# Will this change to a Trainium2 kernel pass its check?

The kernel runs 3 model parts in a row (whispd, granmoe, helium) on the 8 cores of one Trainium2 chip. It is written with Tile and Bass and kept as a source tree under src/, which a build step joins into one file. The check builds it, runs it in the instruction-level simulator with the race detector on, and compares the outputs with a reference. The source before the change passes.

## The change

~~~diff
--- a/src/schedule.py
+++ b/src/schedule.py
@@ -5,9 +5,10 @@
 from src.common.exchange import opened
 from src.common.stream import Gate
 from src.granmoe import config as gconfig, enter as genter, experts, loads as gloads, plan as gplan, result as gresult, select
-from src.helium import attn, config as hconfig, enter as henter, loads as hloads, out, past, plan as hplan, qkv as hqkv, rope
-from src.whispd import config as wconfig, cross_attn, enter, ffn, loads as wloads, masks, memory, out_proj, plan, qkv, result, self_attn
+from src.helium import attn, config as hconfig, enter as henter, loads as hloads, out as hout, past, plan as hplan, qkv as hqkv, rope
+from src.whispd import config as wconfig, cross_attn, enter, ffn, loads as wloads, masks, memory, plan, qkv, result, self_attn
 from src.whispd.config import LOW
+from src.whispd.out_proj import Out
 STAGES = ["w_in", "w_qkv", "w_self", "w_mix1", "w_out1", "w_cq", "w_cross", "w_mix2", "w_out2", "w_up", "w_down", "w_sum",
           "g_in", "g_exp", "g_mix", "h_in", "h_qkv", "h_attn", "h_mix", "h_out", "end"]
 GROUPS = [*wconfig.VECTORS, *hconfig.VECTORS]
@@ -25,7 +26,6 @@
     yield from hloads.trig(k)
     yield from gloads.loads(k, "g0 [mix2] u0 d0 g1 u1 [low] d1 g2 u2 d2 g3 u3 d3")
     yield from hloads.past(k, "k")
-    yield Gate("tokens")
     yield from hloads.weights(k, "qkv")
     yield from hloads.past(k, "v")
     yield from hloads.weights(k, "o")
@@ -43,6 +43,7 @@
     masks.run(k)
     qkv.clear_queries(k, "q")
     g.memset(k["kB"][64:, :], 0.0)
+    g.memset(k["quarters"][:], ffn.QUARTER)
     qkv.set_ones(k, k["v1"])
     g.memset(k["pT1"][:, :, 96:], 0.0)
     qkv.set_ones(k, k["cv0"])
@@ -58,7 +59,6 @@
         self_attn.run(k, bg)
         k.stage("w_mix1")
         x.gather("mix1", k["mix1"][:], "R p a t -> S p R a t")
-    enter.residual(k)
 def cross_attention(k, bg, pair, keys, values):
     bg.step(6)
     pair.to_pair(*keys, memory.ENGINES, 0)
@@ -71,7 +71,8 @@
         bg.drain()
         pair.to_pair(*values, memory.ENGINES, 1)
     k.stage("w_out1")
-    out_proj.run(k, "rx1", "woA", "woB", "xb1", "x_1", "h2", "h2T", "whispd_g_c", "whispd_b_c", fill)
+    out = Out(k, "bo_row")
+    out.run("rx1", "woA", "woB", enter.own_rows(k), "x_1", "h2", "h2T", "whispd_g_c", "whispd_b_c", fill)
     with opened(k, k["rx2"][:]) as x:
         k.stage("w_cq")
         cross_attn.queries(k)
@@ -80,14 +81,13 @@
         pair.pair_sent("values", values[0], memory.ENGINES, 1)
         k.stage("w_mix2")
         x.gather("mix2", k["mix2"][:], "R p a t -> S p R a t")
-    cross_attn.residual(k)
-    ffn.residual(k)
     warm.run(k, 14, 6)
 def feed_forward(k):
     with opened(k, k["rx3"][:]) as x:
         k.stage("w_out2")
+        out = Out(k, "bco_row")
         gelu = lambda: k.nc.scalar.preload_act_table(ACT.Gelu_apprx_tanh)
-        out_proj.run(k, "rx2", "wcoA", "wcoB", "xb2", "x_2", "h3", "h3T", "whispd_g_m", "whispd_b_m", lambda: warm.run(k, 12, 6), gelu)
+        out.run("rx2", "wcoA", "wcoB", k["x_1"], "x_2", "h3", "h3T", "whispd_g_m", "whispd_b_m", lambda: warm.run(k, 12, 6), gelu)
         k.stage("w_up")
         ffn.up(k)
         k.nc.scalar.preload_act_table_set(norms.TABLES)
@@ -150,9 +150,9 @@
     warm.run(k, 10, 1)
     with opened(k, k["rx9"][:]) as x:
         k.stage("h_out")
-        out.run(k)
+        hout.run(k)
         x.gather("out", k["hy"][:], "R b c -> S b R c")
-    out.store(k)
+    hout.store(k)
 def run(k):
     with k.tc.manual_schedule(engines={EngineType.PE, EngineType.Activation, EngineType.DVE, EngineType.Pool}):
         setup(k)
--- a/src/whispd/cross_attn.py
+++ b/src/whispd/cross_attn.py
@@ -1,10 +1,8 @@
 from src.common import softmax
-from src.common.dt import ALU, F32, XY
+from src.common.dt import F32, XY
 from src.whispd.config import COLS, HALF, SCALE
 from src.whispd.mix import divide, turn
 from src.whispd.qkv import V, project, split_queries
-def residual(k):
-    k.nc.gpsimd.tensor_tensor(k["xb2"][:], k["x_1"][:], k["bco_row"][:], ALU.add)
 def queries(k):
     for j, (cols, rows) in enumerate(((slice(0, 128), 128), (slice(128, COLS), 64))):
         ps = k.banks.tile(j, (rows, HALF), F32, "cq_ps")
@@ -43,7 +41,7 @@
         for i in range(4 * n, 4 * n + 4):
             k.nc.tensor.matmul(self.pv[:, h, :], k["pT2"][:, 12 * h + i, :], k[f"cv{i // 6}"][:, i % 6, h, :], start=i == 0, stop=i == 11)
         if n == 2:
-            divide(k, k["mixn2"], self.pv[:, h, :], h, k["bcv_row"])
+            divide(k, k["mixn2"], self.pv[:, h, :], h, k["bv_all"][:, 1, :])
 ORDER = "s00 s01 s10 w00 w01 w02 s11 m00 m01 m02 s20 w10 w11 w12 s21 m10 m11 m12 w20 w21 w22 m20 m21 m22"
 def run(k):
     heads = Heads(k)
--- a/src/whispd/enter.py
+++ b/src/whispd/enter.py
@@ -30,7 +30,6 @@
     for i in range(2):
         norms.scale(k, h[:, i, :], x[:, i, :], mv[:, i, :], rstd[:, i:i + 1])
     turn(k, [h[:, i, :] for i in range(2)], k["h1T"], "whispd_g_a", "whispd_b_a", (0, 1), HALF)
-def residual(k):
-    own = k["x2"][:, bass.ds(k.ids.pool % 2, 1), :].rearrange("p o d -> p (o d)")
-    k.nc.gpsimd.tensor_tensor(k["xb1"][:], own, k["bo_row"][:], ALU.add)
+def own_rows(k):
+    return k["x2"][:, bass.ds(k.ids.dve % 2, 1), :].rearrange("p o d -> p (o d)")
 
--- a/src/whispd/ffn.py
+++ b/src/whispd/ffn.py
@@ -2,19 +2,17 @@
 from src.common.gemm import chain
 from src.whispd.config import GROUPS, HALF, KT
 QUARTER = 1 / GROUPS
-def residual(k):
-    k.nc.gpsimd.tensor_scalar(k["bdown_row"][:], k["bdown_row"][:], QUARTER, None, ALU.mult)
 def up(k):
     nc = k.nc
     for m in range(KT):
         ps = k.banks.tile(m, (128, HALF), F32, "up_ps")
         chain(k, ps[:], ((k["wup"][:, c, m * 128:(m + 1) * 128], k["h3T"][:, c, :]) for c in range(KT)))
         nc.scalar.activation(k["hidT"][:, m, :], ps[:], ACT.Gelu_apprx_tanh, bias=k.vec.col("whispd_b_up", m))
-    nc.vector.scalar_tensor_tensor(k["xb3"][:], k["x_2"][:], QUARTER, k["bdown_row"][:], ALU.mult, ALU.add)
 def down(k):
     for n in range(2):
         cols = slice(n * 384, (n + 1) * 384)
         ps = k.banks.tile(6 + n, (HALF, 384), F32, "down_ps")
-        chain(k, ps[:], ((k["hidT"][:, m, :], k["wdown"][:, m, cols]) for m in range(KT)))
-        k.nc.vector.tensor_tensor(k["part"][:, cols], ps[:], k["xb3"][:, cols], ALU.add)
+        k.nc.tensor.matmul(ps[:], k["quarters"][:], k["bdown_row"][:, cols], start=True, stop=False)
+        chain(k, ps[:], ((k["hidT"][:, m, :], k["wdown"][:, m, cols]) for m in range(KT)), first=False)
+        k.nc.vector.scalar_tensor_tensor(k["part"][:, cols], k["x_2"][:, cols], QUARTER, ps[:], ALU.mult, ALU.add)
 
--- a/src/whispd/loads.py
+++ b/src/whispd/loads.py
@@ -5,8 +5,8 @@
     return w[:, :].rearrange("(p c) n -> p c n", c=KT)
 def rows(w):
     return w[:, :].rearrange("(k p) n -> p k n", p=128)
-def row(k, name, parts=128):
-    return Load(f"b{name}_row", k.ins[f"whispd_b_{name}"][:].partition_broadcast(parts))
+def row(k, name):
+    return Load(f"b{name}_row", k.ins[f"whispd_b_{name}"][:].rearrange("(r c) -> r c", r=1))
 def heads(w):
     w = w[:, :].rearrange("(g j) n -> j g n", j=COLS)
     return w[:128], w[128:]
@@ -22,22 +22,22 @@
     yield Load("wk", wide(w["k"]))
     yield from vectors.loads(k, qk)
     yield Load("wv", wide(w["v"]))
-    yield row(k, "v", HALF)
+    yield row(k, "v")
     yield Load("mem0", mem[:, :3, :])
     yield Load("wck", wide(w["ck"]))
     yield Load("mem1", mem[:, 3:, :])
-    yield row(k, "o", HALF)
+    yield row(k, "o")
     yield Load("wcv", wide(w["cv"]))
-    yield row(k, "cv", HALF)
+    yield row(k, "cv")
     for part, src in zip("AB", heads(w["o"])):
         yield Load(f"wo{part}", src)
     yield from vectors.loads(k, later)
     yield Load("wcq", rows(w["cq"]))
 def second(k):
-    yield row(k, "co", HALF)
+    yield row(k, "co")
     for part, src in zip("AB", heads(k.ins["whispd_w_co"])):
         yield from pieces(f"wco{part}", src)
-    yield row(k, "down", HALF)
+    yield row(k, "down")
     for n in ("up", "down"):
         yield from pieces(f"w{n}", rows(k.ins[f"whispd_w_{n}"]))
 
--- a/src/whispd/out_proj.py
+++ b/src/whispd/out_proj.py
@@ -3,24 +3,31 @@
 from src.common.consts import eps
 from src.common.dt import ALU, F32
 from src.common.gemm import chain
-from src.whispd.config import D, GROUPS, HALF, LN_EPS
+from src.whispd.config import GROUPS, HALF, LN_EPS
 from src.whispd.enter import turn
-def run(k, rx, wA, wB, residual, x, h, hT, gain, bias, fill, normed=lambda: None):
-    mine = k[rx][:].rearrange("p (g h) a t -> p h g a t", h=2)[:, bass.ds(k.ids.pe % 2, 1), :, :, :]
-    mine = mine.rearrange("p o g a t -> p (o g) a t")
-    stats = k.small.tile([HALF, 2, 6], F32, name=f"st_{x}")
-    mv = k.small.tile([HALF, 2], F32, name=f"mv_{x}")
-    rstd = k.small.tile([HALF, 1], F32, name=f"rs_{x}")
-    for n in range(2):
-        cols = slice(n * 384, (n + 1) * 384)
-        ps = k.banks.tile(n, (HALF, 384), F32, "o_ps")
-        pairs = [(mine[:, g, 0, :], k[wA][:, g, cols]) for g in range(GROUPS)]
-        pairs += [(mine[0:64, g, 1, :], k[wB][:, g, cols]) for g in range(GROUPS)]
-        chain(k, ps[:], pairs)
-        k.nc.vector.tensor_tensor(k[x][:, cols], ps[:], k[residual][:, cols], ALU.add)
-        norms.row_stats(k, k[x][:, cols], 1, stats, n)
-    norms.center(k, k[h][:], k[x][:], stats[:], mv[:], rstd[:], eps(k, LN_EPS, HALF))
-    normed()
-    fill()
-    turn(k, [k[h]], k[hT], gain, bias, (2, 3), HALF, "c")
+class Out:
+    def __init__(self, k, bias):
+        self.k, self.ps = k, []
+        for n in range(2):
+            ps = k.banks.tile(n, (HALF, 384), F32, "o_ps")
+            k.nc.tensor.matmul(ps[:], k["ones"][0:1, :HALF], k[bias][:, n * 384:(n + 1) * 384], start=True, stop=False)
+            self.ps.append(ps)
+    def run(self, rx, wA, wB, residual, x, h, hT, gain, bias, fill, normed=lambda: None):
+        k = self.k
+        mine = k[rx][:].rearrange("p (g h) a t -> p h g a t", h=2)[:, bass.ds(k.ids.pe % 2, 1), :, :, :]
+        mine = mine.rearrange("p o g a t -> p (o g) a t")
+        stats = k.small.tile([HALF, 2, 6], F32, name=f"st_{x}")
+        mv = k.small.tile([HALF, 2], F32, name=f"mv_{x}")
+        rstd = k.small.tile([HALF, 1], F32, name=f"rs_{x}")
+        for n, ps in enumerate(self.ps):
+            cols = slice(n * 384, (n + 1) * 384)
+            pairs = [(mine[:, g, 0, :], k[wA][:, g, cols]) for g in range(GROUPS)]
+            pairs += [(mine[0:64, g, 1, :], k[wB][:, g, cols]) for g in range(GROUPS)]
+            chain(k, ps[:], pairs, first=False)
+            k.nc.vector.tensor_tensor(k[x][:, cols], ps[:], residual[:, cols], ALU.add)
+            norms.row_stats(k, k[x][:, cols], 1, stats, n)
+        norms.center(k, k[h][:], k[x][:], stats[:], mv[:], rstd[:], eps(k, LN_EPS, HALF))
+        normed()
+        fill()
+        turn(k, [k[h]], k[hT], gain, bias, (2, 3), HALF, "c")
 
--- a/src/whispd/plan.py
+++ b/src/whispd/plan.py
@@ -2,11 +2,12 @@
 from src.common.dt import BF16, F32
 from src.whispd.config import COLS, D, E, HALF, HEADS, KT, LOW, S
 BUFS = [
-    Buf("x2", (HALF, 2, D), BF16, "w_in", "w_mix1"),
+    Buf("x2", (HALF, 2, D), BF16, "w_in", "w_out1"),
     Buf("h1", (HALF, 2, D), BF16, "w_in", "w_qkv"),
     Buf("h1T", (128, KT, 2 * HALF), BF16, "w_in", "w_qkv"),
     *[Buf(n, (128, KT, COLS), BF16, "w_in", "w_qkv") for n in ("wq", "wk", "wv")],
-    Buf("bv_row", (HALF, COLS), BF16, "w_in", "w_self"),
+    Buf("bv_row", (1, COLS), BF16, "w_in", "w_self"),
+    Buf("bv_all", (HALF, 2, COLS), F32, "w_self", "w_cross"),
     *[Buf(f"q{h}", (128, HALF), BF16, "w_in", "w_self") for h in range(3)],
     Buf("kA", (128, 2 * HALF), BF16, "w_qkv", "w_self"),
     Buf("kB", (128, 2 * HALF), BF16, "w_in", "w_self"),
@@ -19,13 +20,13 @@
     Buf("rx1", (128, 8, 2, HALF), BF16, "w_in", "w_out1"),
     Buf("woA", (128, 4, D), BF16, "w_in", "w_out1"),
     Buf("woB", (64, 4, D), BF16, "w_in", "w_out1"),
-    *[Buf(n, (HALF, D), BF16, "w_in", "w_up") for n in ("bo_row", "bco_row", "bdown_row")],
-    Buf("xb1", (HALF, D), F32, "w_in", "w_out1"),
-    Buf("x_1", (HALF, D), F32, "w_out1", "w_mix2"),
+    *[Buf(n, (1, D), BF16, "w_in", "w_down") for n in ("bo_row", "bco_row", "bdown_row")],
+    Buf("quarters", (1, HALF), BF16, "w_in", "w_down"),
+    Buf("x_1", (HALF, D), F32, "w_out1", "w_out2"),
     Buf("h2", (HALF, D), BF16, "w_out1", "w_out1"),
     Buf("h2T", (128, KT, HALF), BF16, "w_out1", "w_cq"),
     *[Buf(n, (128, KT, COLS), BF16, "w_in", {"wcq": "w_cq", "wck": "w_out1", "wcv": "w_cross"}[n]) for n in ("wcq", "wck", "wcv")],
-    Buf("bcv_row", (HALF, COLS), BF16, "w_in", "w_cross"),
+    Buf("bcv_row", (1, COLS), BF16, "w_in", "w_self"),
     *[Buf(f"mem{i}", (128, 3, D), BF16, "w_in", "w_mix1") for i in range(2)],
     Buf("memT", (128, KT, S // 2), BF16, "w_in", "w_cross"),
     Buf("wck2", (128, KT, 128), BF16, "w_in", "w_out1"),
@@ -40,11 +41,9 @@
     Buf("rx2", (128, 8, 2, HALF), BF16, "w_in", "w_out2"),
     Buf("wcoA", (128, 4, D), BF16, "w_in", "w_out2"),
     Buf("wcoB", (64, 4, D), BF16, "w_in", "w_out2"),
-    Buf("xb2", (HALF, D), F32, "w_mix2", "w_out2"),
-    Buf("x_2", (HALF, D), F32, "w_out2", "w_up"),
+    Buf("x_2", (HALF, D), F32, "w_out2", "w_down"),
     Buf("h3", (HALF, D), BF16, "w_out2", "w_out2"),
     Buf("h3T", (128, KT, HALF), BF16, "w_out2", "w_up"),
-    Buf("xb3", (HALF, D), F32, "w_up", "w_down"),
     Buf("wup", (128, KT, D), BF16, "w_in", "w_up"),
     Buf("wdown", (128, KT, D), BF16, "w_in", "w_down"),
     Buf("hidT", (128, KT, HALF), BF16, "w_up", "w_down"),
--- a/src/whispd/self_attn.py
+++ b/src/whispd/self_attn.py
@@ -1,6 +1,6 @@
 from src.common import softmax, warm
 from src.common.dt import F32
-from src.whispd.config import HALF, SCALE
+from src.whispd.config import COLS, HALF, SCALE
 from src.whispd.mix import divide, turn
 from src.whispd.qkv import V
 def keys(k, h):
@@ -22,11 +22,17 @@
     pv = k.banks.tile(bank, (128, V), F32, "pv1_ps")
     for i in range(2):
         k.nc.tensor.matmul(pv[:], k["pT1"][:, 2 * h + i, :], k["v1"][:, i, h, :], start=i == 0, stop=i == 1)
-    divide(k, k["mixn1"], pv, h, k["bv_row"])
+    divide(k, k["mixn1"], pv, h, k["bv_all"][:, 0, :])
+def value_biases(k, bank):
+    ps = k.banks.tile(bank, (HALF, 2, COLS), F32, "bv_ps")
+    for i, name in enumerate(("bv_row", "bcv_row")):
+        k.nc.tensor.matmul(ps[:, i, :], k["ones"][0:1, :HALF], k[name][:], start=True, stop=True)
+    k.nc.scalar.copy(k["bv_all"][:], ps[:])
 def run(k, bg):
     mx = k.small.tile([HALF, 3], F32, name="max1")
     for h in range(3):
         scores(k, h, mx)
+    value_biases(k, 3)
     bg.step(2)
     weights(k, 0)
     weights(k, 1)
~~~

## Review

The change removes residual tiles, shortens bias rows to one partition, opens groups in two PSUM banks before either is joined and deletes a Gate named tokens. The order of stages decides most lifetimes. In what order does src/schedule.py issue the stages up to feed_forward, and where does the tokens Gate stand?

~~~text
$ cat -n src/schedule.py | sed -n '1,80p'
1	from concourse.mybir import EngineType
2	from src.common import consts, ids, norms, stream, vectors, warm
3	from src.common.background import Background
4	from src.common.dt import ACT
5	from src.common.exchange import opened
6	from src.common.stream import Gate
7	from src.granmoe import config as gconfig, enter as genter, experts, loads as gloads, plan as gplan, result as gresult, select
8	from src.helium import attn, config as hconfig, enter as henter, loads as hloads, out, past, plan as hplan, qkv as hqkv, rope
9	from src.whispd import config as wconfig, cross_attn, enter, ffn, loads as wloads, masks, memory, out_proj, plan, qkv, result, self_attn
10	from src.whispd.config import LOW
11	STAGES = ["w_in", "w_qkv", "w_self", "w_mix1", "w_out1", "w_cq", "w_cross", "w_mix2", "w_out2", "w_up", "w_down", "w_sum",
12	          "g_in", "g_exp", "g_mix", "h_in", "h_qkv", "h_attn", "h_mix", "h_out", "end"]
13	GROUPS = [*wconfig.VECTORS, *hconfig.VECTORS]
14	SHARDS = {**wconfig.SHARDS, **gconfig.SHARDS, **hconfig.SHARDS}
15	def bufs():
16	    small = [*consts.bufs("w_in", "end"), *ids.bufs("w_in", "end"), *vectors.bufs(GROUPS, "w_in", "h_in")]
17	    return [*small, *plan.BUFS, *gplan.BUFS, *hplan.BUFS]
18	def loads(k):
19	    yield from wloads.loads(k)
20	    yield Gate("keys")
21	    yield from wloads.second(k)
22	    for group in hconfig.VECTORS:
23	        yield from vectors.loads(k, group)
24	    yield from gloads.gates(k)
25	    yield from hloads.trig(k)
26	    yield from gloads.loads(k, "g0 [mix2] u0 d0 g1 u1 [low] d1 g2 u2 d2 g3 u3 d3")
27	    yield from hloads.past(k, "k")
28	    yield Gate("tokens")
29	    yield from hloads.weights(k, "qkv")
30	    yield from hloads.past(k, "v")
31	    yield from hloads.weights(k, "o")
32	def setup(k):
33	    k.ids = ids.Ids(k.nc)
34	    k.vec = vectors.Vectors(k, GROUPS)
35	    k.stream = stream.Stream(k, loads(k))
36	    k.stage("w_in")
37	    k.nc.scalar.preload_act_table_set(norms.TABLES)
38	    consts.make(k)
39	    ids.load(k)
40	    k.vec.widen(wconfig.VECTORS[0])
41	def late_setup(k):
42	    g = k.nc.gpsimd
43	    masks.run(k)
44	    qkv.clear_queries(k, "q")
45	    g.memset(k["kB"][64:, :], 0.0)
46	    qkv.set_ones(k, k["v1"])
47	    g.memset(k["pT1"][:, :, 96:], 0.0)
48	    qkv.set_ones(k, k["cv0"])
49	    for m in ("mix1", "mix2"):
50	        g.memset(k[m][64:, 1, :], 0.0)
51	    memory.twice(k)
52	def self_attention(k, bg):
53	    with opened(k, k["rx1"][:]) as x:
54	        late_setup(k)
55	        k.stage("w_qkv")
56	        qkv.run(k)
57	        k.stage("w_self")
58	        self_attn.run(k, bg)
59	        k.stage("w_mix1")
60	        x.gather("mix1", k["mix1"][:], "R p a t -> S p R a t")
61	    enter.residual(k)
62	def cross_attention(k, bg, pair, keys, values):
63	    bg.step(6)
64	    pair.to_pair(*keys, memory.ENGINES, 0)
65	    k.vec.widen(wconfig.VECTORS[2], 6)
66	    warm.run(k, 4, 6)
67	    pair.pair_sent("keys", keys[0], memory.ENGINES, 0)
68	    qkv.clear_queries(k, "cq")
69	    k.nc.gpsimd.memset(k["pT2"][:, :, 96:], 0.0)
70	    def fill():
71	        bg.drain()
72	        pair.to_pair(*values, memory.ENGINES, 1)
73	    k.stage("w_out1")
74	    out_proj.run(k, "rx1", "woA", "woB", "xb1", "x_1", "h2", "h2T", "whispd_g_c", "whispd_b_c", fill)
75	    with opened(k, k["rx2"][:]) as x:
76	        k.stage("w_cq")
77	        cross_attn.queries(k)
78	        k.stage("w_cross")
79	        cross_attn.run(k)
80	        pair.pair_sent("values", values[0], memory.ENGINES, 1)
~~~

Self attention, cross_attention and out_proj follow one another there, and Gate tokens stands at line 28 between the key past and the qkv weights. What do the lines of src/schedule.py from 80 on issue, and how are feed_forward and the later models entered?

~~~text
$ cat -n src/schedule.py | sed -n '80,159p'
80	        pair.pair_sent("values", values[0], memory.ENGINES, 1)
81	        k.stage("w_mix2")
82	        x.gather("mix2", k["mix2"][:], "R p a t -> S p R a t")
83	    cross_attn.residual(k)
84	    ffn.residual(k)
85	    warm.run(k, 14, 6)
86	def feed_forward(k):
87	    with opened(k, k["rx3"][:]) as x:
88	        k.stage("w_out2")
89	        gelu = lambda: k.nc.scalar.preload_act_table(ACT.Gelu_apprx_tanh)
90	        out_proj.run(k, "rx2", "wcoA", "wcoB", "xb2", "x_2", "h3", "h3T", "whispd_g_m", "whispd_b_m", lambda: warm.run(k, 12, 6), gelu)
91	        k.stage("w_up")
92	        ffn.up(k)
93	        k.nc.scalar.preload_act_table_set(norms.TABLES)
94	        k.stage("w_down")
95	        ffn.down(k)
96	        k.stage("w_sum")
97	        x.gather("low", k["part"][:LOW, :], "R p d -> S p R d")
98	    with opened(k, k["rx3b"][:], stream="side") as x:
99	        x.gather("high", k["part"][LOW:, :], "R p d -> S p R d")
100	    select.run(k)
101	    k.vec.widen(hconfig.VECTORS[0], 0)
102	    rope.make(k, 1)
103	    warm.run(k, 16, 2)
104	def whispd(k):
105	    bg = Background(memory.units(k))
106	    keys, values = ([part(k, j) for j in range(2)] for part in (memory.key_parts, memory.value_parts))
107	    with opened(k, *keys[1], *values[1], stream="pair", sends=2) as pair:
108	        warm.run(k, 3, 7)
109	        found = enter.stats(k)
110	        k.stream.advance()
111	        enter.run(k, *found)
112	        k.vec.widen(wconfig.VECTORS[1], 4)
113	        pair.meet()
114	    self_attention(k, bg)
115	    cross_attention(k, bg, pair, keys, values)
116	    feed_forward(k)
117	def granmoe(k):
118	    with opened(k, k["rx5"][:]) as x:
119	        k.stage("g_in")
120	        genter.run(k, (6, 7))
121	        k.stage("g_exp")
122	        experts.run(k, lambda: genter.token_norms(k, 4))
123	        k.stage("g_mix")
124	        gresult.tokens(k, hconfig.ROWS, 0)
125	        x.gather("tokens", k["y5"][:].rearrange("p c t -> p (c t)"), "R p n -> S p R n", hold=True)
126	    with opened(k, k["rx6"][:], stream="side") as x:
127	        x.scatter("parts", k["yb"][:], "R (S t) d -> S (R t) d")
128	    k.nc.scalar.preload_act_table_set(norms.TABLES)
129	    past.zeros(k)
130	    past.run(k)
131	    result.high(k, 1)
132	    result.rows(k, 2)
133	    genter.own_rows(k, 3)
134	def helium(k):
135	    with opened(k, k["rx7"][:], stream="side") as x:
136	        k.stage("h_in")
137	        henter.run(k)
138	        henter.token_norms(k)
139	        k.stage("h_qkv")
140	        hqkv.run(k)
141	        gresult.rows(k, 6)
142	        x.gather("rows", k["y16"][:], "R t d -> S (R t) d")
143	    with opened(k, k["rx8"][:]) as x:
144	        k.stage("h_attn")
145	        attn.run(k)
146	        k.stage("h_mix")
147	        x.gather("heads", k["hmix"][:], "R p n -> S p R n")
148	    gresult.store(k)
149	    henter.natural(k)
150	    warm.run(k, 10, 1)
151	    with opened(k, k["rx9"][:]) as x:
152	        k.stage("h_out")
153	        out.run(k)
154	        x.gather("out", k["hy"][:], "R b c -> S b R c")
155	    out.store(k)
156	def run(k):
157	    with k.tc.manual_schedule(engines={EngineType.PE, EngineType.Activation, EngineType.DVE, EngineType.Pool}):
158	        setup(k)
159	        whispd(k)
~~~

The same results leave the meaning of Gate open, since the change deletes one. How does src/common/stream.py treat a Gate, and what starts and orders the loads?

~~~text
$ cat -n src/common/stream.py | sed -n '1,44p'
1	from typing import NamedTuple
2	from src.common import order
3	RING = 24
4	class Load(NamedTuple):
5	    buf: str
6	    src: object
7	    part: object = slice(None)
8	def pieces(buf, src, width=256):
9	    for at in range(0, src.shape[2], width):
10	        cols = slice(at, at + width)
11	        yield Load(buf, src[:, :, cols], (slice(None), slice(None), cols))
12	class Gate(NamedTuple):
13	    mark: str
14	class Stream:
15	    def __init__(self, k, loads):
16	        self.k, self.loads, self.next, self.count = k, list(loads), 0, 0
17	        self.held = None
18	        self.sems = [k.tc.alloc_semaphore(f"load{i}") for i in range(RING)]
19	    def advance(self):
20	        k = self.k
21	        while self.next < len(self.loads):
22	            one = self.loads[self.next]
23	            if isinstance(one, Gate):
24	                if one.mark not in k.marks:
25	                    return
26	                self.held = k.marks[one.mark]
27	                self.next += 1
28	                continue
29	            if not k.arena.open(one.buf):
30	                return
31	            first = self.next
32	            while self.next < len(self.loads) and getattr(self.loads[self.next], "buf", None) == one.buf:
33	                self.next += 1
34	            self.issue(self.loads[first:self.next])
35	    def issue(self, parts):
36	        k, sem = self.k, self.sems[self.count % RING]
37	        self.count += 1
38	        tile = k[parts[0].buf]
39	        with k.tc.tile_critical(name=f"load_{parts[0].buf}", done={(sem, 16 * len(parts)): [tile[:]]}) as section:
40	            for one in parts:
41	                k.nc.sync.dma_start(out=tile[one.part], in_=one.src).then_inc(sem, 16)
42	        if self.held is not None:
43	            order.after(k, section, self.held, "loads wait for the exchange")
44	            self.held = None
~~~

A Gate blocks the stream until its mark is set and makes the next load wait for it, and a load is issued only once arena.open is true for its buffer. How does src/common/arena.py place tiles, and when does open become true?

~~~text
$ cat -n src/common/arena.py | sed -n '1,43p'
1	from typing import NamedTuple
2	from src.common.dt import nbytes
3	LIMIT = 200 * 1024
4	STEP = 64
5	class Buf(NamedTuple):
6	    name: str
7	    shape: tuple
8	    dtype: object
9	    first: str
10	    last: str
11	def lay_out(bufs, stages):
12	    at = {s: i for i, s in enumerate(stages)}
13	    span = {b.name: (at[b.first], at[b.last], -(-nbytes(b.shape, b.dtype) // STEP) * STEP) for b in bufs}
14	    assert len(span) == len(bufs), "two buffers of one name"
15	    placed, offsets = [], {}
16	    for b in sorted(bufs, key=lambda b: (span[b.name][0] - span[b.name][1], -span[b.name][2])):
17	        first, last, size = span[b.name]
18	        assert first <= last, b
19	        busy = sorted((o, o + n) for o, n, f, l in placed if f <= last and first <= l)
20	        o = 0
21	        for lo, hi in busy:
22	            if o + size <= lo:
23	                break
24	            o = max(o, hi)
25	        placed.append((o, size, first, last))
26	        offsets[b.name] = o
27	    top = max(o + n for o, n, _, _ in placed)
28	    assert top <= LIMIT, f"SBUF plan takes {top} of {LIMIT} bytes"
29	    return offsets, top
30	class Arena:
31	    def __init__(self, pool, bufs, stages):
32	        self.pool, self.bufs, self.tiles = pool, {b.name: b for b in bufs}, {}
33	        self.at = {s: i for i, s in enumerate(stages)}
34	        self.now = 0
35	        self.offsets, self.top = lay_out(bufs, stages)
36	    def open(self, name):
37	        return self.at[self.bufs[name].first] <= self.now
38	    def __getitem__(self, name):
39	        b = self.bufs[name]
40	        assert self.at[b.first] <= self.now <= self.at[b.last], f"{name} is used outside its stages ({b.first} to {b.last})"
41	        if name not in self.tiles:
42	            self.tiles[name] = self.pool.tile(list(b.shape), b.dtype, name=name, offset=self.offsets[name])
43	        return self.tiles[name]
~~~

The earlier lines leave open how PSUM banks are shared, and the change opens groups in two of them before either is joined. Which bank numbers and which readers does src/whispd/memory.py use, whose units are issued before and after the new accumulation of out_proj?

~~~text
$ cat -n src/whispd/memory.py | sed -n '1,49p'
1	from src.common import transpose
2	from src.common.dt import ACT, BF16, F32
3	from src.common.gemm import chain
4	from src.whispd.config import COLS, E, KT
5	TILES = 6
6	RING = (4, 5, 6, 7)
7	def turn(k, i, bank):
8	    t = k.banks.tile(bank, (128, KT, 128), BF16, "memT_ps")
9	    transpose.blocks(k, t, k[f"mem{i // 3}"][:, i % 3, :], range(KT), 128)
10	    out = k["memT"][:, :, i * 128:(i + 1) * 128]
11	    (k.nc.scalar.copy if i < 4 else k.nc.vector.tensor_copy)(out, t[:])
12	def keys(k, n, part, bank):
13	    cols = slice(n * 384, (n + 1) * 384)
14	    ps = k.banks.tile(bank, (128, 384), F32, "ck_ps")
15	    if part == 0:
16	        chain(k, ps[:], ((k["wck"][:, c, 0:128], k["memT"][:, c, cols]) for c in range(KT)))
17	        k.nc.scalar.activation(k["ckA0"][:, cols], ps[:], ACT.Identity, bias=k.vec.col("whispd_b_ck"))
18	    else:
19	        chain(k, ps[:], ((k["wck2"][:, c, :], k["memT"][:, c, cols]) for c in range(KT)))
20	        k.nc.scalar.activation(k["ckB0"][:, cols], ps[:], ACT.Identity, bias=k["bck2"][:])
21	def twice(k):
22	    for j in range(2):
23	        k.nc.gpsimd.tensor_copy(k["wck2"][:, :, 64 * j:64 * j + 64], k["wck"][:, :, 128:COLS])
24	    k.nc.gpsimd.tensor_copy(k["bck2"][0:64, :], k.vec.col("whispd_b_ck", 1, 64))
25	    k.nc.gpsimd.tensor_copy(k["bck2"][64:128, :], k.vec.col("whispd_b_ck", 1, 64))
26	def values(k, i, bank):
27	    ps = k.banks.tile(bank, (128, COLS), F32, "cv_ps")
28	    chain(k, ps[:], ((k["memT"][:, c, i * 128:(i + 1) * 128], k["wcv"][:, c, :]) for c in range(KT)))
29	    k.nc.scalar.copy(k["cv0"][:, i, :, :E], ps[:].rearrange("p (h e) -> p h e", e=E))
30	def units(k):
31	    ring = 0
32	    for n in range(2):
33	        for i in range(3 * n, 3 * n + 3):
34	            turn(k, i, RING[ring % 4])
35	            ring += 1
36	            yield
37	        for part in range(2):
38	            keys(k, n, part, RING[ring % 4])
39	            ring += 1
40	            yield
41	    for i in range(TILES):
42	        values(k, i, RING[ring % 4])
43	        ring += 1
44	        yield
45	ENGINES = (0x00FF, 0xFF00)
46	def key_parts(k, j):
47	    return [k[f"ck{n}{j}"][:] for n in "AB"]
48	def value_parts(k, j):
49	    return [k[f"cv{j}"][:, s, :, :] for s in (slice(0, 3), slice(3, 6))]
~~~

Tile lifetimes depend on src/whispd/plan.py, whose entries the change shortens and lengthens. Which buffers share which stages, including mix1, mix2, part, pT1, pT2 and the receive tiles?

~~~text
$ cat -n src/whispd/plan.py | sed -n '1,57p'
1	from src.common.arena import Buf
2	from src.common.dt import BF16, F32
3	from src.whispd.config import COLS, D, E, HALF, HEADS, KT, LOW, S
4	BUFS = [
5	    Buf("x2", (HALF, 2, D), BF16, "w_in", "w_mix1"),
6	    Buf("h1", (HALF, 2, D), BF16, "w_in", "w_qkv"),
7	    Buf("h1T", (128, KT, 2 * HALF), BF16, "w_in", "w_qkv"),
8	    *[Buf(n, (128, KT, COLS), BF16, "w_in", "w_qkv") for n in ("wq", "wk", "wv")],
9	    Buf("bv_row", (HALF, COLS), BF16, "w_in", "w_self"),
10	    *[Buf(f"q{h}", (128, HALF), BF16, "w_in", "w_self") for h in range(3)],
11	    Buf("kA", (128, 2 * HALF), BF16, "w_qkv", "w_self"),
12	    Buf("kB", (128, 2 * HALF), BF16, "w_in", "w_self"),
13	    Buf("v1", (HALF, 2, HEADS, E + 1), BF16, "w_in", "w_self"),
14	    *[Buf(n, (HALF, 2, HALF), BF16, "w_in", "w_self") for n in ("mask", "maskT")],
15	    Buf("diag1", (HALF, 3, HALF), BF16, "w_self", "w_self"),
16	    Buf("pT1", (HALF, 6, 128), BF16, "w_in", "w_self"),
17	    Buf("mixn1", (HALF, COLS), BF16, "w_self", "w_self"),
18	    Buf("mix1", (128, 2, HALF), BF16, "w_in", "w_mix1"),
19	    Buf("rx1", (128, 8, 2, HALF), BF16, "w_in", "w_out1"),
20	    Buf("woA", (128, 4, D), BF16, "w_in", "w_out1"),
21	    Buf("woB", (64, 4, D), BF16, "w_in", "w_out1"),
22	    *[Buf(n, (HALF, D), BF16, "w_in", "w_up") for n in ("bo_row", "bco_row", "bdown_row")],
23	    Buf("xb1", (HALF, D), F32, "w_in", "w_out1"),
24	    Buf("x_1", (HALF, D), F32, "w_out1", "w_mix2"),
25	    Buf("h2", (HALF, D), BF16, "w_out1", "w_out1"),
26	    Buf("h2T", (128, KT, HALF), BF16, "w_out1", "w_cq"),
27	    *[Buf(n, (128, KT, COLS), BF16, "w_in", {"wcq": "w_cq", "wck": "w_out1", "wcv": "w_cross"}[n]) for n in ("wcq", "wck", "wcv")],
28	    Buf("bcv_row", (HALF, COLS), BF16, "w_in", "w_cross"),
29	    *[Buf(f"mem{i}", (128, 3, D), BF16, "w_in", "w_mix1") for i in range(2)],
30	    Buf("memT", (128, KT, S // 2), BF16, "w_in", "w_cross"),
31	    Buf("wck2", (128, KT, 128), BF16, "w_in", "w_out1"),
32	    Buf("bck2", (128, 1), F32, "w_in", "w_out1"),
33	    *[Buf(f"{n}{i}", (128, S // 2), BF16, "w_in", "w_cross") for n in ("ckA", "ckB") for i in range(2)],
34	    *[Buf(f"cv{i}", (128, 6, HEADS, E + 1), BF16, "w_in", "w_cross") for i in range(2)],
35	    *[Buf(f"cq{h}", (128, HALF), BF16, "w_in", "w_cross") for h in range(3)],
36	    Buf("diag2", (HALF, 3, HALF), BF16, "w_cross", "w_cross"),
37	    Buf("pT2", (128, 36, 128), BF16, "w_mix1", "w_cross"),
38	    Buf("mixn2", (HALF, COLS), BF16, "w_cross", "w_cross"),
39	    Buf("mix2", (128, 2, HALF), BF16, "w_in", "w_mix2"),
40	    Buf("rx2", (128, 8, 2, HALF), BF16, "w_in", "w_out2"),
41	    Buf("wcoA", (128, 4, D), BF16, "w_in", "w_out2"),
42	    Buf("wcoB", (64, 4, D), BF16, "w_in", "w_out2"),
43	    Buf("xb2", (HALF, D), F32, "w_mix2", "w_out2"),
44	    Buf("x_2", (HALF, D), F32, "w_out2", "w_up"),
45	    Buf("h3", (HALF, D), BF16, "w_out2", "w_out2"),
46	    Buf("h3T", (128, KT, HALF), BF16, "w_out2", "w_up"),
47	    Buf("xb3", (HALF, D), F32, "w_up", "w_down"),
48	    Buf("wup", (128, KT, D), BF16, "w_in", "w_up"),
49	    Buf("wdown", (128, KT, D), BF16, "w_in", "w_down"),
50	    Buf("hidT", (128, KT, HALF), BF16, "w_up", "w_down"),
51	    Buf("part", (HALF, D), BF16, "w_in", "w_sum"),
52	    Buf("y0Tb", (128, KT, 64), BF16, "g_mix", "g_mix"),
53	    Buf("y0", (128, D), BF16, "g_mix", "g_mix"),
54	    Buf("y0b", (64, D), BF16, "g_mix", "g_mix"),
55	    Buf("rx3", (LOW, 8, D), BF16, "w_mix2", "g_in"),
56	    Buf("rx3b", (HALF - LOW, 8, D), BF16, "w_mix2", "g_mix"),
57	]
~~~

Those lines showed the banks memory.py rotates, 4 to 7, and the old lifetimes. The stream reuses 24 semaphores, so a load and the load 24 issues later use the same one. The helium vector groups take load semaphores in src/schedule.py lines 22 and 23. How many loads does one group make in src/common/vectors.py, and how does widen read them?

~~~text
$ cat -n src/common/vectors.py | sed -n '1,67p'
1	from typing import NamedTuple
2	from src.common.arena import Buf
3	from src.common.dt import BF16, F32, P
4	from src.common.stream import Load
5	class Vec(NamedTuple):
6	    name: str
7	    size: int
8	    major: str = "p"
9	    @property
10	    def tiles(self):
11	        return -(-self.size // P)
12	class Group(NamedTuple):
13	    name: str
14	    vecs: tuple
15	    @property
16	    def major(self):
17	        return self.vecs[0].major
18	    @property
19	    def columns(self):
20	        return sum(v.tiles for v in self.vecs)
21	    @property
22	    def staged(self):
23	        if self.major == "p":
24	            return (P, self.columns)
25	        return (self.columns, P) if self.major == "c" else (len(self.vecs), self.vecs[0].size)
26	def bufs(groups, first, last):
27	    for g in groups:
28	        yield Buf(g.name + "_b", g.staged, BF16, first, last)
29	        yield Buf(g.name, (P, g.columns), F32, first, last)
30	def loads(k, group):
31	    at = 0
32	    for i, v in enumerate(group.vecs):
33	        src = k.ins[v.name]
34	        if v.major == "p":
35	            yield Load(group.name + "_b", src[:].rearrange("(p c) -> p c", p=P), (slice(None), slice(at, at + v.tiles)))
36	        elif v.major == "c":
37	            yield Load(group.name + "_b", src[:].rearrange("(r c) -> r c", c=P), slice(at, at + v.tiles))
38	        else:
39	            yield Load(group.name + "_b", src[:].rearrange("(r c) -> r c", r=1), slice(i, i + 1))
40	        at += v.tiles
41	class Vectors:
42	    def __init__(self, k, groups):
43	        self.k, self.at = k, {}
44	        for g in groups:
45	            at = 0
46	            for i, v in enumerate(g.vecs):
47	                self.at[v.name] = (g.name, i, len(g.vecs)) if g.major == "r" else (g.name, at, 1)
48	                at += v.tiles
49	    def widen(self, group, bank=None):
50	        nc, b, out = self.k.nc, self.k[group.name + "_b"], self.k[group.name]
51	        if group.major == "p":
52	            nc.gpsimd.tensor_copy(out[:], b[:])
53	            return
54	        n, width = b.shape
55	        ident = self.k["ident"][:n, :n]
56	        t = self.k.banks.tile(bank, (P, group.columns), BF16, "vec_t")
57	        for c in range(-(-width // P)):
58	            w = min(P, width - c * P)
59	            nc.tensor.transpose(t[:w, c * n:(c + 1) * n], b[:, c * P:c * P + w], ident)
60	            nc.vector.tensor_copy(out[:w, c * n:(c + 1) * n], t[:w, c * n:(c + 1) * n])
61	    def col(self, name, i=0, rows=P):
62	        group, at, step = self.at[name]
63	        return self.k[group][:rows, at + i * step:at + i * step + 1]
64	    def cols(self, name, lo, hi):
65	        group, at, step = self.at[name]
66	        assert step == 1
67	        return self.k[group][:, at + lo:at + hi]
~~~

The whispd part of the stream is needed for the same count. What is the order of loads in the whole of src/whispd/loads.py?

~~~text
$ cat -n src/whispd/loads.py | sed -n '1,42p'
1	from src.common import vectors
2	from src.common.stream import Gate, Load, pieces
3	from src.whispd.config import COLS, HALF, KT, LOW, VECTORS
4	def wide(w):
5	    return w[:, :].rearrange("(p c) n -> p c n", c=KT)
6	def rows(w):
7	    return w[:, :].rearrange("(k p) n -> p k n", p=128)
8	def row(k, name, parts=128):
9	    return Load(f"b{name}_row", k.ins[f"whispd_b_{name}"][:].partition_broadcast(parts))
10	def heads(w):
11	    w = w[:, :].rearrange("(g j) n -> j g n", j=COLS)
12	    return w[:128], w[128:]
13	def loads(k):
14	    w = {n: k.ins[f"whispd_w_{n}"] for n in ("q", "k", "v", "o", "cq", "ck", "cv")}
15	    x, mem = k.ins["whispd_x"], rows(k.ins["whispd_mem"])
16	    inward, qk, later = VECTORS
17	    yield Load("x2", x[:2 * LOW, :].rearrange("(i t) d -> t i d", i=2), slice(0, LOW))
18	    yield Load("x2", x[2 * LOW:, :].rearrange("(i t) d -> t i d", i=2), slice(LOW, HALF))
19	    yield from vectors.loads(k, inward)
20	    yield Load("wq", wide(w["q"]))
21	    yield Gate("x")
22	    yield Load("wk", wide(w["k"]))
23	    yield from vectors.loads(k, qk)
24	    yield Load("wv", wide(w["v"]))
25	    yield row(k, "v", HALF)
26	    yield Load("mem0", mem[:, :3, :])
27	    yield Load("wck", wide(w["ck"]))
28	    yield Load("mem1", mem[:, 3:, :])
29	    yield row(k, "o", HALF)
30	    yield Load("wcv", wide(w["cv"]))
31	    yield row(k, "cv", HALF)
32	    for part, src in zip("AB", heads(w["o"])):
33	        yield Load(f"wo{part}", src)
34	    yield from vectors.loads(k, later)
35	    yield Load("wcq", rows(w["cq"]))
36	def second(k):
37	    yield row(k, "co", HALF)
38	    for part, src in zip("AB", heads(k.ins["whispd_w_co"])):
39	        yield from pieces(f"wco{part}", src)
40	    yield row(k, "down", HALF)
41	    for n in ("up", "down"):
42	        yield from pieces(f"w{n}", rows(k.ins[f"whispd_w_{n}"]))
~~~

The later models need lifetimes, because the deleted gate concerns their weights. In which stages do the helium weight and past buffers open and close in src/helium/plan.py?

~~~text
$ cat -n src/helium/plan.py | sed -n '1,39p'
1	from src.common.arena import Buf
2	from src.common.dt import BF16, F32
3	from src.helium.config import B, D, DT, E, G, N, OUT, PAST, UNIQUE
4	BUFS = [
5	    Buf("hwq", (128, DT, G * E), BF16, "g_in", "h_qkv"),
6	    Buf("hwk", (128, DT, E), BF16, "g_in", "h_qkv"),
7	    Buf("hwv", (128, DT, E), BF16, "g_in", "h_qkv"),
8	    Buf("hwo", (128, DT, OUT), BF16, "g_in", "h_out"),
9	    Buf("kpast", (PAST, B, E), BF16, "g_in", "g_mix"),
10	    Buf("vpast", (PAST, B, E), BF16, "g_in", "h_attn"),
11	    Buf("kT", (E, B, PAST), BF16, "g_mix", "h_attn"),
12	    Buf("trig", (2, 64), BF16, "w_in", "g_exp"),
13	    Buf("trig2", (2, 128), BF16, "w_sum", "w_sum"),
14	    Buf("trig_col", (128, 2), F32, "w_sum", "w_sum"),
15	    Buf("swap", (128, 128), F32, "w_sum", "w_sum"),
16	    Buf("turn", (128, 128), F32, "w_sum", "h_qkv"),
17	    Buf("ones_f", (128, 128), F32, "w_sum", "h_attn"),
18	    Buf("hx", (128, UNIQUE, B), BF16, "h_in", "h_out"),
19	    Buf("hxg", (128, DT, N), BF16, "h_in", "h_qkv"),
20	    Buf("hsq", (128, UNIQUE, B), BF16, "h_in", "h_in"),
21	    Buf("hxn", (B, UNIQUE, 128), BF16, "h_in", "h_out"),
22	    Buf("hrstd", (128, N), F32, "h_in", "h_qkv"),
23	    Buf("hrow", (N, 1), F32, "h_in", "h_qkv"),
24	    Buf("hq_f", (E, N), F32, "h_qkv", "h_qkv"),
25	    Buf("hk_f", (E, N), F32, "h_qkv", "h_qkv"),
26	    Buf("hq", (E, N), BF16, "h_qkv", "h_attn"),
27	    Buf("hk", (E, N), BF16, "h_qkv", "h_attn"),
28	    Buf("hv", (N, E), BF16, "h_qkv", "h_attn"),
29	    Buf("qmask", (E, 25 * N), BF16, "g_mix", "h_attn"),
30	    Buf("hprod", (E, N), F32, "h_attn", "h_attn"),
31	    Buf("hdiag", (N, N), BF16, "h_attn", "h_attn"),
32	    Buf("hnew", (N, N), BF16, "h_attn", "h_attn"),
33	    Buf("hp", (PAST, N), BF16, "h_attn", "h_attn"),
34	    Buf("hinv", (E, N), F32, "h_attn", "h_attn"),
35	    Buf("hmix", (E, N), BF16, "h_attn", "h_mix"),
36	    Buf("rx8", (E, 8, N), BF16, "g_exp", "h_out"),
37	    Buf("hy", (B, OUT), BF16, "h_out", "end"),
38	    Buf("rx9", (B, 8, OUT), BF16, "g_exp", "end"),
39	]
~~~

The new bias tile needs its readers. Which lines of src/whispd/self_attn.py use banks 0 to 3, and what precedes and follows the proposed value_biases after the scores loop at line 29?

~~~text
$ cat -n src/whispd/self_attn.py | sed -n '1,40p'
1	from src.common import softmax, warm
2	from src.common.dt import F32
3	from src.whispd.config import HALF, SCALE
4	from src.whispd.mix import divide, turn
5	from src.whispd.qkv import V
6	def keys(k, h):
7	    return k["kB" if h == 2 else "kA"]
8	def scores(k, h, mx):
9	    ps = k.banks.tile(h, (HALF, 2 * HALF), F32, "s1_ps")
10	    k.nc.tensor.matmul(ps[:], k["ident"][:HALF, :HALF], k["mask"][:].rearrange("p i t -> p (i t)"), start=True, stop=False)
11	    k.nc.tensor.matmul(ps[:], k[f"q{h}"][:], keys(k, h)[:], start=False, stop=True)
12	    softmax.row_max(k, mx[:, h:h + 1], ps[:])
13	    softmax.neg_diag(k, k["diag1"][:, h, :], mx[:, h:h + 1], HALF)
14	def weights(k, h):
15	    st = k.banks.tile(h, (HALF, 2, HALF), F32, "st1_ps")
16	    k.nc.tensor.matmul(st[:], k["ident"][:HALF, :HALF], k["maskT"][:], start=True, stop=False)
17	    softmax.shift(k, st[:], k["diag1"][:, h:h + 1, :].to_broadcast([HALF, 2, HALF]), HALF, start=False)
18	    for i in range(2):
19	        k.nc.tensor.matmul(st[:, i, :], keys(k, h)[:, i * HALF:(i + 1) * HALF], k[f"q{h}"][:], start=False, stop=i == 1)
20	    softmax.exp(k, k["pT1"][:, 2 * h:2 * h + 2, :HALF], st[:], SCALE)
21	def mix(k, h, bank):
22	    pv = k.banks.tile(bank, (128, V), F32, "pv1_ps")
23	    for i in range(2):
24	        k.nc.tensor.matmul(pv[:], k["pT1"][:, 2 * h + i, :], k["v1"][:, i, h, :], start=i == 0, stop=i == 1)
25	    divide(k, k["mixn1"], pv, h, k["bv_row"])
26	def run(k, bg):
27	    mx = k.small.tile([HALF, 3], F32, name="max1")
28	    for h in range(3):
29	        scores(k, h, mx)
30	    bg.step(2)
31	    weights(k, 0)
32	    weights(k, 1)
33	    bg.step()
34	    mix(k, 0, 3)
35	    weights(k, 2)
36	    mix(k, 1, 0)
37	    bg.step()
38	    mix(k, 2, 1)
39	    warm.run(k, 2, 4)
40	    turn(k, k["mix1"], k["mixn1"], (3, 2))
~~~

The load count needs helium's number of vector groups. What does src/helium/config.py set?

~~~text
$ grep -rnE . src/helium/config.py
1:from src.common.ids import SPLIT8
2:from src.common.vectors import Group, Vec
3:B, D, E, PAST = 24, 2048, 128, 128
4:G = 2
5:N = B * G
6:DT = D // 128
7:UNIQUE = 8
8:OUT = D // 8
9:EPS = 1e-06
10:SCALE = 0.088388348
11:ROWS = slice(1, 48, 2)
12:SHARDS = {f"helium_w_{n}": (None, SPLIT8) for n in "qkvo"}
13:SHARDS |= {f"helium_{n}_past": (None, SPLIT8, None, None) for n in "kv"}
14:VECTORS = [Group("vec_gh", (Vec("granmoe_g_m", 1024, "c"), Vec("helium_g_a", D, "c")))]
~~~

The vec groups number four, so the stream makes 44 loads. Which engine does row_stats use, does chain honour first, and which lines take ids.dve, ids.pe or ids.pool?

~~~text
$ grep -rnE 'ids\.(dve|pe|pool)|start=.*first|bn_stats|import .*\bALU\b|def (chain|row_stats|after|behind)|add_dep|zip\(|start=True|desync|SYNC,|QUEUE,' src
src/common/ids.py:18:    k.nc.gpsimd.dma_start(out=k["place"][:], in_=table[bass.ds(k.ids.pool, 1), :].partition_broadcast(P))
src/common/warm.py:5:        k.nc.tensor.matmul(ps[:], k["zeros"][:, :128], k["zeros"][:], start=True, stop=True)
src/common/gemm.py:1:def chain(k, out, pairs, first=True, last=True):
src/common/gemm.py:4:        one = k.nc.tensor.matmul(out, lhsT, rhs, start=first and i == 0, stop=last and i == len(pairs) - 1)
src/common/order.py:6:def after(k, one, earlier, reason):
src/common/order.py:7:    k.tc.add_manual_dep(ins_of(one), ins_of(earlier).name, SYNC, reason=reason)
src/common/order.py:8:def behind(k, one, earlier, reason):
src/common/order.py:9:    k.tc.add_manual_dep(ins_of(one), ins_of(earlier).name, QUEUE, reason=reason)
src/common/consts.py:2:from src.common.dt import ALU, BF16, F32, P
src/common/exchange.py:31:                for dst, src, mask in zip(dsts, srcs, engines, strict=True)
src/common/softmax.py:1:from src.common.dt import ACT, ALU, X
src/common/norms.py:1:from src.common.dt import ACT, ALU
src/common/norms.py:6:def row_stats(k, x, pieces, stats, at=0):
src/common/norms.py:8:    return [k.nc.vector.bn_stats(stats[:, at + i, :], x[:, i * w:(i + 1) * w]) for i in range(pieces)][0]
src/whispd/cross_attn.py:2:from src.common.dt import ALU, F32, XY
src/whispd/cross_attn.py:25:            mm = k.nc.tensor.matmul(s[:, n, :384], k[f"cq{h}"][:], keys(k, h, j, n * 384, 384), start=True, stop=True)
src/whispd/cross_attn.py:36:        softmax.shift(k, st[:], k["diag2"][:, h:h + 1, :].to_broadcast([HALF, 4, HALF]), 128, start=True)
src/whispd/mix.py:1:from src.common.dt import ALU, BF16, F32
src/whispd/masks.py:3:from src.common.dt import ALU, F32
src/whispd/masks.py:6:    g, mine = k.nc.gpsimd, bass.ds(k.ids.pool % 2, 1)
src/whispd/enter.py:4:from src.common.dt import ACT, ALU, BF16, F32
src/whispd/enter.py:34:    own = k["x2"][:, bass.ds(k.ids.pool % 2, 1), :].rearrange("p o d -> p (o d)")
src/whispd/self_attn.py:10:    k.nc.tensor.matmul(ps[:], k["ident"][:HALF, :HALF], k["mask"][:].rearrange("p i t -> p (i t)"), start=True, stop=False)
src/whispd/self_attn.py:16:    k.nc.tensor.matmul(st[:], k["ident"][:HALF, :HALF], k["maskT"][:], start=True, stop=False)
src/whispd/ffn.py:1:from src.common.dt import ACT, ALU, F32
src/whispd/out_proj.py:4:from src.common.dt import ALU, F32
src/whispd/out_proj.py:9:    mine = k[rx][:].rearrange("p (g h) a t -> p h g a t", h=2)[:, bass.ds(k.ids.pe % 2, 1), :, :, :]
src/whispd/loads.py:32:    for part, src in zip("AB", heads(w["o"])):
src/whispd/loads.py:38:    for part, src in zip("AB", heads(k.ins["whispd_w_co"])):
src/whispd/qkv.py:2:from src.common.dt import ALU, F32
src/whispd/qkv.py:19:    own, both = bass.ds(k.ids.pe % 2 * HALF, HALF), slice(0, 2 * HALF)
src/granmoe/experts.py:1:from src.common.dt import ACT, ALU, BF16, F32
src/granmoe/result.py:1:from src.common.dt import ALU, F32
src/granmoe/result.py:6:        k.nc.tensor.matmul(ps[:, c, :], k["yb"][:, c * 128:(c + 1) * 128], k["ident"][:, which], start=True, stop=True)
src/granmoe/result.py:12:        k.nc.tensor.matmul(ps[:], k["sum16"][:], k["rx6"][:, cols], start=True, stop=True)
src/granmoe/select.py:2:from src.common.dt import ALU, F32
src/granmoe/enter.py:3:from src.common.dt import ACT, ALU, F32
src/granmoe/enter.py:34:        k.nc.tensor.matmul(ps[:], k["sel16"][:], k["y0"][:, cols], start=True, stop=True)
src/helium/attn.py:2:from src.common.dt import ACT, ALU, BF16, F32
src/helium/attn.py:10:    nc.tensor.matmul(s[:, PAST:], k["hprod"][:], k["ones_f"][:, 0:1], start=True, stop=True)
(51 lines in all)
~~~

row_stats reads on nc.vector and chain passes first into start. The engine list at src/schedule.py line 157 leaves out the sync queue; how Tile orders its loads stays open.

## Verdict

1. The bias adds of xb1 and xb2 move from Pool to PE matmuls and that of xb3 from DVE, these residual tiles vanish, x2, x_1, x_2, bo_row, bco_row and bdown_row live longer, bcv_row shorter, and Gate tokens goes.
2. Banks: Out opens banks 0 and 1 immediately before run; memory.py line 6 uses 4 to 7, the warm calls beside it use 6, its turn gets 2 and 3. value_biases closes both groups in bank 3 before mix takes it (self_attn.py line 34).
3. Lifetimes: arena.py line 40 asserts stages; the new ranges cover the reads. row_stats was already on nc.vector (norms.py line 8). One-partition loads already exist (vectors.py line 39).
4. Memory: LIMIT is 204800 bytes; fragmentation was not worked through.
5. Semaphores: 44 loads, RING 24. hwq to hwo are 39 to 43 and share with 15 to 19, among them bco_row (17) with hwv (41). bdown_row (20) has no partner. These loads are issued at g_in, after part and the low gate; hwv's early start would need sync reordering, which was not read. This weighs most and stays open.
6. Deadlock: hw slots open at g_in and overlap tiles that end by w_sum; no line showed a wait back.
7. Values: the sums match the old ones. Likely passes.

Forecast: passes.

## The check

~~~text
tile_stack_whispd_granmoe_helium.py: 47 modules, 1322 lines
Relative error of output 0 in the simulator: 4.686e-03
Relative error of output 1 in the simulator: 4.886e-03
Relative error of output 2 in the simulator: 5.819e-03
1 passed
~~~

## What the pass rests on

The check passed, with relative errors of 4.686e-03, 4.886e-03 and 5.819e-03. The bias matmuls leave groups open for a later chain, and docs/trainium-docs/memories/02-psum.md lines 156 to 169 were named on that. What does the simulator do when start is set on an open group?

~~~text
$ cat -n docs/trainium-docs/memories/02-psum.md | sed -n '150,175p'
(library or docs, not printed)
~~~

The doc lines asked for beside this one concern the open group. Which lines of the changed src/whispd/out_proj.py open it, join it and read its result?

~~~text
$ cat -n src/whispd/out_proj.py | sed -n '1,33p'
1	from concourse import bass
2	from src.common import norms
3	from src.common.consts import eps
4	from src.common.dt import ALU, F32
5	from src.common.gemm import chain
6	from src.whispd.config import GROUPS, HALF, LN_EPS
7	from src.whispd.enter import turn
8	class Out:
9	    def __init__(self, k, bias):
10	        self.k, self.ps = k, []
11	        for n in range(2):
12	            ps = k.banks.tile(n, (HALF, 384), F32, "o_ps")
13	            k.nc.tensor.matmul(ps[:], k["ones"][0:1, :HALF], k[bias][:, n * 384:(n + 1) * 384], start=True, stop=False)
14	            self.ps.append(ps)
15	    def run(self, rx, wA, wB, residual, x, h, hT, gain, bias, fill, normed=lambda: None):
16	        k = self.k
17	        mine = k[rx][:].rearrange("p (g h) a t -> p h g a t", h=2)[:, bass.ds(k.ids.pe % 2, 1), :, :, :]
18	        mine = mine.rearrange("p o g a t -> p (o g) a t")
19	        stats = k.small.tile([HALF, 2, 6], F32, name=f"st_{x}")
20	        mv = k.small.tile([HALF, 2], F32, name=f"mv_{x}")
21	        rstd = k.small.tile([HALF, 1], F32, name=f"rs_{x}")
22	        for n, ps in enumerate(self.ps):
23	            cols = slice(n * 384, (n + 1) * 384)
24	            pairs = [(mine[:, g, 0, :], k[wA][:, g, cols]) for g in range(GROUPS)]
25	            pairs += [(mine[0:64, g, 1, :], k[wB][:, g, cols]) for g in range(GROUPS)]
26	            chain(k, ps[:], pairs, first=False)
27	            k.nc.vector.tensor_tensor(k[x][:, cols], ps[:], residual[:, cols], ALU.add)
28	            norms.row_stats(k, k[x][:, cols], 1, stats, n)
29	        norms.center(k, k[h][:], k[x][:], stats[:], mv[:], rstd[:], eps(k, LN_EPS, HALF))
30	        normed()
31	        fill()
32	        turn(k, [k[h]], k[hT], gain, bias, (2, 3), HALF, "c")
~~~

out_proj.py lines 11 to 14 open groups in banks 0 and 1 before line 26 joins either. docs/trainium-docs/programming-models/02-tile.md line 61 was named for offset tiles. When is an earlier tile at one offset released, and what may still use it?

~~~text
$ cat -n docs/trainium-docs/programming-models/02-tile.md | sed -n '52,72p'
(library or docs, not printed)
~~~

The docs lines showed, in the example, an offset tile whose load waits for the stores of the two earlier tiles on its bytes, and, in line 62, that the compile ends in a deadlock if a single instruction has its source and its target in two offset tiles that share bytes. Out holds two groups open until run. Does the build find a cycle when both groups share bank 0?

Line 12 of src/whispd/out_proj.py gives the two open groups banks 0 and 1. This choice lets PE write both biases before run joins either. With both tiles in bank 0, the second bias matmul must wait until the first tile's last user, the DVE add at line 27, is done. That add waits for the chain at line 26, which stands behind the second bias matmul in the manual order of PE at src/schedule.py line 157. The wait then closes on itself, and the scheduler should report a deadlock at the build.

~~~diff
--- a/src/whispd/out_proj.py
+++ b/src/whispd/out_proj.py
@@ -9,7 +9,7 @@
     def __init__(self, k, bias):
         self.k, self.ps = k, []
         for n in range(2):
-            ps = k.banks.tile(n, (HALF, 384), F32, "o_ps")
+            ps = k.banks.tile(0, (HALF, 384), F32, "o_ps")
             k.nc.tensor.matmul(ps[:], k["ones"][0:1, :HALF], k[bias][:, n * 384:(n + 1) * 384], start=True, stop=False)
             self.ps.append(ps)
     def run(self, rx, wA, wB, residual, x, h, hT, gain, bias, fill, normed=lambda: None):
~~~

Deadlock at the build, before the 8 cores run: Tile's scheduler reports the second o_ps tile or its bias matmul waiting for the release of the first o_ps tile in bank 0.

~~~text
tile_stack_whispd_granmoe_helium.py: 47 modules, 1322 lines
E   concourse.bass_interp.DeadlockException: Deadlock detected!
E   Tile o_ps_34_728 (needed by I-729, InstMatmult from src/whispd/out_proj.py:13) is waiting for a slot of tag 'offset=0 bytes=2048 bufs=1 align_bytes=32' of pool 'banks' (bufs=1); all of that tag's slots are held by o_ps_33_726.
E   Tile wg2_1391 (needed by I-2265, InstRemoteWaitInc from src/common/stream.py:39) is waiting for a slot of tag 'offset=105280 bytes=8192 bufs=1 align_bytes=32' of pool 'arena' (bufs=1); live tiles on the bytes of that tag's free slots: ckA0_144, ckA1_146, ckB0_145, cv1_149, wcv_212.
E   Tile wd2_1403 (needed by I-2275, InstRemoteWaitInc from src/common/stream.py:39) is waiting for a slot of tag 'offset=121664 bytes=8192 bufs=1 align_bytes=32' of pool 'arena' (bufs=1); live tiles on the bytes of that tag's free slots: woA_222, woB_227.
E   Tile wg3_1411 (needed by I-2280, InstRemoteWaitInc from src/common/stream.py:39) is waiting for a slot of tag 'offset=77248 bytes=8192 bufs=1 align_bytes=32' of pool 'arena' (bufs=1); live tiles on the bytes of that tag's free slots: wcoA_670, wcoB_677.
E   Tile vpast_1451 (needed by I-2315, InstRemoteWaitInc from src/common/stream.py:39) is waiting for a slot of tag 'offset=68096 bytes=6144 bufs=1 align_bytes=32' of pool 'arena' (bufs=1); live tiles on the bytes of that tag's free slots: wup_689.
E   If the tiles on a line above must be live at the same time, raise bufs= for their tag or give some of them another tag.
E   If tiles on the same bytes must be live at the same time, give one of them other bytes, for example with offset= or a larger ring window.
Core 0 deadlocked waiting for tile slot o_ps_34_728 (space=PSUM, bytes=262144, tag=Some("offset=0 bytes=2048 bufs=1 align_bytes=32_banks_101")) in I-729
Core 0 deadlocked waiting for tile slot wg2_1391 (space=SB, bytes=1048576, tag=Some("offset=105280 bytes=8192 bufs=1 align_bytes=32_arena_95")) in I-2265
Core 0 deadlocked waiting for tile slot wd2_1403 (space=SB, bytes=1048576, tag=Some("offset=121664 bytes=8192 bufs=1 align_bytes=32_arena_95")) in I-2275
Core 0 deadlocked waiting for tile slot wg3_1411 (space=SB, bytes=1048576, tag=Some("offset=77248 bytes=8192 bufs=1 align_bytes=32_arena_95")) in I-2280
Core 0 deadlocked waiting for tile slot vpast_1451 (space=SB, bytes=786432, tag=Some("offset=68096 bytes=6144 bufs=1 align_bytes=32_arena_95")) in I-2315
(cores stuck: [0]; every core's waits and its program are in check.log)
1 failed
~~~

## Why

The changed kernel passes, as the verdict said. In src/whispd/out_proj.py, `Out.__init__` issues a bias matmul into each of two `o_ps` tiles, in banks 0 and 1; `run` then joins each group by a chain with `first=False`, and a vector add reads it. With both tiles in bank 0, the build stopped: `o_ps_34_728`, needed by the matmul at line 13, waited for the slot held by `o_ps_33_726`, whose add comes after that matmul in the written order. That run bears out the bank choice alone; the runs do not isolate the removed `tokens` gate, the 24 load semaphores of src/common/stream.py or the changed lifetimes in src/whispd/plan.py. In these runs, two `o_ps` tiles with both bias matmuls written ahead of the first add held in separate banks and deadlocked at the build in one.

Read before the verdict: src/schedule.py:1-80, src/schedule.py:80-159, src/common/stream.py:1-44, src/common/arena.py:1-43, src/whispd/memory.py:1-49, src/whispd/plan.py:1-57, src/common/vectors.py:1-67, src/whispd/loads.py:1-42, src/helium/plan.py:1-39, src/whispd/self_attn.py:1-40.
